# Will this change to a Trainium2 kernel pass its check?

The kernel runs 3 model parts in a row (swinl, vae, smol135) on the 8 cores of one Trainium2 chip. It is written with Tile and Bass and kept as a source tree under src/, which a build step joins into one file. The check builds it, runs it in the instruction-level simulator with the race detector on, and compares the outputs with a reference. The source before the change passes.

## The change

~~~diff
--- a/src/schedule.py
+++ b/src/schedule.py
@@ -21,13 +21,12 @@
     for i, one in enumerate(swinl_loads.mlp(k)):
         stream.issue(k, [one, *small[7 * i : 7 * i + 7]])
     stream.issue(k, [*vae_loads.first(k), *swinl_loads.down(k), *vae_loads.second(k)])
-    stream.issue(k, smol_loads.cache(k, "k"))
-    stream.issue(k, smol_loads.attention(k, (k.sem("gn2.in"), 16)))
-    stream.issue(k, smol_loads.cache(k, "v", (k.sem("x2r.in"), 16)))
+    stream.issue(k, smol_loads.cache(k, "k", (k.sem("gn1.in"), 16)))
+    stream.issue(k, smol_loads.attention(k, (k.sem("x2r.in"), 16)))
+    stream.issue(k, smol_loads.cache(k, "v"))
     stream.issue(k, smol_loads.mlp(k))
 def swinl(k):
     consts.make(k)
-    consts.turn(k, 0, 7)
     qkv.prepare(k)
     ln1.run(k)
     hand.prepare(k)
@@ -55,16 +54,16 @@
     hand.send(k)
     down.matmuls(k, 0, 1, 16, 24)
     down.evacuate(k, 0, 1)
-    down.matmuls(k, 1, 0, 0, 10)
+    down.matmuls(k, 1, 0, 0, 14)
     conv.first_norm(k)
     hand.edges(k)
     out.send(k, stage0, 0)
-    down.matmuls(k, 1, 0, 10, 12)
+    down.matmuls(k, 1, 0, 14, 16)
     conv.first(k)
     conv.statistics(k)
-    down.matmuls(k, 1, 0, 12, 15)
+    down.matmuls(k, 1, 0, 16, 19)
     conv.exchange_stats(k)
-    down.matmuls(k, 1, 0, 15, 24)
+    down.matmuls(k, 1, 0, 19, 24)
     down.evacuate(k, 1, 0)
     down.matmuls(k, 1, 1, 0, 24)
     conv.second_norm(k)
@@ -73,23 +72,23 @@
     conv.second(k)
     conv.residual(k)
     prep.rotation(k)
-    free = (k.sem("x2.dve"), 8)
     for chunk, bank in enumerate((0, 1, 6, 7)):
-        prep.turn_keys(k, chunk, bank, free)
+        prep.turn_keys(k, chunk, bank, (k.sem("x2.dve"), 8))
     prep.turn_keys(k, 4, 0, (k.sem("keys.act"), 1))
+    prep.turn_keys(k, 5, 1, (k.sem("keys.dve"), 1))
+    query.norm(k)
     query.rows_of_x2(k)
-    query.norm(k)
     query.project(k)
     attend.scores(k)
-    prep.turn_keys(k, 5, 4)
-    prep.turn_keys(k, 6, 5)
+    attend.softmax(k)
+    prep.turn_keys(k, 6, 4)
+    prep.turn_keys(k, 7, 5)
+    prep.turn_keys(k, 8, 4, (k.sem("keys.act"), 4))
     attend.mix(k)
     vout.run(k)
     vout.send(k, stage1)
 def smol135(k):
     smol_qkv.tokens(k)
-    prep.turn_keys(k, 7, 0)
-    prep.turn_keys(k, 8, 1)
     smol_qkv.norm(k)
     smol_qkv.project(k)
     smol_qkv.rotate(k)
@@ -118,7 +117,7 @@
 FIRST_TOO = FIRST_ONLY | {
     f"smol.{n}" for n in ("kc", "vc", "w_qk", "w_v", "w_o", "w_gu", "w_dn", "onesf", "maskL", "maskR", "own", "sel", "rot", "xo", "q2", "p")
 }
-SECOND_TOO = {"smol.kc", "vae.y1", "vae.identf", "ident", "vecs", "mhalf"}
+SECOND_TOO = {"vae.y1", "vae.identf", "ident", "vecs", "mhalf"}
 def run(tc, ins, outs):
     k = Ctx(tc, ins, outs)
     stage0 = tc.nc.dram_tensor("y0_stage", [1280, 768], BF)
--- a/src/smol135/qkv.py
+++ b/src/smol135/qkv.py
@@ -62,8 +62,6 @@
     k.pe.wait_ge(k.sem("smol.rot"), 6)
     k.pe.wait_ge(k.sem("tiles.act"), v.MVT + 2)
     k.pe.wait_ge(k.sem("tiles.dve"), v.MVT + 2)
-    k.pe.wait_ge(k.sem("keys.act"), 5)
-    k.pe.wait_ge(k.sem("keys.dve"), 4)
     for odd in (0, 1):
         rows = slice(64 * odd, 64 * odd + 64)
         heads = t["smol.qkT"][rows].rearrange("p m b -> p (m b)")
--- a/src/swinl/ln1.py
+++ b/src/swinl/ln1.py
@@ -24,15 +24,17 @@
     for i, n in enumerate(c.ROWS):
         k.act.wait_ge(stats, 3 * (i + 1))
         norms.rstd(k, rs[:n, i, 0:1], mv[:n, i, 1:2], t["eps"][:n], power, 2 * (i + 1))
+    k.pe.wait_ge(k.sem("consts"), 2)
     for i, n in enumerate(c.ROWS):
-        pe.warm(k, k.bank[c.B_Q], 4 if i == 0 else 2)
+        pe.warm(k, k.bank[c.B_Q], 8 if i == 0 else 1)
         k.pe.wait_ge(normed, i + 1)
         for kt in range(c.KT):
             out = k.bank16[kt][:, 128 * i : 128 * i + n]
             last = k.pe.transpose(out, xn[:n, i, kt :: c.KT], t["ident"][:n, :n])
             if i == 2:
                 last.then_inc(turned, 1)
-    pe.warm(k, k.bank[c.B_Q], 4)
+    consts.turn(k, 0, c.B_K)
+    pe.warm(k, k.bank[c.B_Q], 3)
     k.dve.wait_ge(*landed(k, c.L_GB))
     k.dve.tensor_copy(t["swinl.gbf"], t["swinl.gb"]).then_inc(k.sem("prep"), 1)
     k.dve.wait_ge(k.sem("prep"), 3)
--- a/src/vae/attend.py
+++ b/src/vae/attend.py
@@ -16,9 +16,8 @@
             )
             if ci == c.KT - 1:
                 last.then_inc(k.sem("vattn.scores"), 1)
-def mix(k):
-    t = k.t
-    p, pT, rows, mx, sm, mix = (t[f"vae.{n}"] for n in ("p", "pT", "x2rows", "mx", "sm", "mix"))
+def softmax(k):
+    p, mx, sm = (k.t[f"vae.{n}"] for n in ("p", "mx", "sm"))
     s = k.sem("vattn.dve")
     for half in (0, 1):
         k.dve.wait_ge(k.sem("vattn.scores"), half + 1)
@@ -35,6 +34,9 @@
     k.dve.tensor_tensor(sm[: c.Q, 2:3], sm[: c.Q, 0:1], sm[: c.Q, 1:2], ALU.add).then_inc(s, 1)
     k.dve.wait_ge(s, 4)
     k.dve.reciprocal(sm[: c.Q, 3:4], sm[: c.Q, 2:3]).then_inc(s, 1)
+def mix(k):
+    t, s = k.t, k.sem("vattn.dve")
+    p, pT, rows, sm, mix = (t[f"vae.{n}"] for n in ("p", "pT", "x2rows", "sm", "mix"))
     k.pe.wait_ge(k.sem("tiles.dve"), c.QKT + 2)
     k.pe.wait_ge(k.sem("tiles.act"), c.QKT + 2)
     for r in range(8):
@@ -49,8 +51,8 @@
     k.dve.wait_ge(k.sem("vattn.turned"), 2)
     k.dve.tensor_copy(flat[: c.OWN, 4 * c.Q :], k.bank16[c.B_PT[1]][: c.OWN, : 4 * c.Q]).then_inc(k.sem("vattn.pT_dve"), 1)
     k.pe.wait_ge(k.sem("x2r.in"), 16)
-    k.pe.wait_ge(k.sem("keys.act"), 4)
-    k.pe.wait_ge(k.sem("keys.dve"), 3)
+    k.pe.wait_ge(k.sem("keys.act"), 5)
+    k.pe.wait_ge(k.sem("keys.dve"), 4)
     for r in range(8):
         k.pe.wait_ge(k.sem("vattn.pT" if r < 4 else "vattn.pT_dve"), 1)
         for half in (0, 1):
--- a/src/vae/query.py
+++ b/src/vae/query.py
@@ -41,7 +41,6 @@
     exchange.gather(k, t["vae.x2rows"][: c.OWN], t["vae.x2r"][: c.OWN], k.sem("x2r.in"), k.sem("sent"))
 def norm(k):
     groupnorm.affine(k, 2, "gn3", vec(k, "vae_g_at", 0, 4), vec(k, "vae_b_at", 0, 4), k.bank[c.B_GROUP3], c.EPS)
-    pe.warm(k, k.bank[c.B_QK[1]], 4)
 def project(k):
     t = k.t
     on_dve, on_act, on_pe = k.sem("tiles.dve"), k.sem("tiles.act"), k.sem("tiles.pe")
@@ -50,6 +49,7 @@
     k.dve.wait_ge(k.sem("gn3"), groupnorm.DONE)
     k.act.wait_ge(k.sem("gn3"), groupnorm.DONE)
     k.act.wait_ge(k.sem("x2.shared"), 1)
+    k.dve.wait_ge(k.sem("x2.shared"), 1)
     for kt in range(c.KT):
         if kt % 2:
             k.act.activation(hq[:, kt], t["vae.x2q"][:, kt], ACT.Identity, bias=d[:, kt : kt + 1], scale=a[:, kt : kt + 1]).then_inc(on_act, 1)
@@ -58,7 +58,7 @@
     k.pe.wait_ge(*landed(k, c.L_Q))
     k.pe.wait_ge(k.sem("x2.dve"), 8)
     k.pe.wait_ge(k.sem("keys.act"), 3)
-    k.pe.wait_ge(k.sem("keys.dve"), 2)
+    k.pe.wait_ge(k.sem("keys.dve"), 3)
     by_input(k, t["vae.w_q"], hq, c.B_Q, c.HQ)
     for co in range(c.KT):
         src = k.bank[c.B_Q[co]][:, : c.Q]
~~~

## Review

The diff changes src/schedule.py most: the waits of the cache and attention loads, query.norm before query.rows_of_x2, turn_keys chunks 5 to 8, and the removal of smol.kc from SECOND_TOO. The question for this reading: what stands before and after each moved call in src/schedule.py?

~~~text
$ cat -n src/schedule.py | sed -n '1,80p'
1	from concourse import mybir
2	from src.common import consts, exchange, stream
3	from src.common.ctx import Ctx
4	from src.common.dt import BF
5	from src.smol135 import ffn, mix, prep, scores
6	from src.smol135 import loads as smol_loads
7	from src.smol135 import qkv as smol_qkv
8	from src.swinl import attn, down, ln1, ln2, mixx, out, qkv, up, wo
9	from src.swinl import loads as swinl_loads
10	from src.swinl.config import B_VECS
11	from src.vae import attend, conv, hand, query, vout
12	from src.vae import loads as vae_loads
13	def load(k):
14	    stream.issue(k, [*swinl_loads.first_norm(k), *consts.loads(k, 0), *swinl_loads.value_bias(k)], k.act)
15	    swinl_loads.inputs(k)
16	    stream.issue(k, swinl_loads.attention(k))
17	    swinl_loads.own_rows(k)
18	    consts.clear(k)
19	    small = [*consts.loads(k, 1), *swinl_loads.rows(k), *vae_loads.rows(k)]
20	    k.sp.wait_ge(k.sem("prep"), 1)
21	    for i, one in enumerate(swinl_loads.mlp(k)):
22	        stream.issue(k, [one, *small[7 * i : 7 * i + 7]])
23	    stream.issue(k, [*vae_loads.first(k), *swinl_loads.down(k), *vae_loads.second(k)])
24	    stream.issue(k, smol_loads.cache(k, "k"))
25	    stream.issue(k, smol_loads.attention(k, (k.sem("gn2.in"), 16)))
26	    stream.issue(k, smol_loads.cache(k, "v", (k.sem("x2r.in"), 16)))
27	    stream.issue(k, smol_loads.mlp(k))
28	def swinl(k):
29	    consts.make(k)
30	    consts.turn(k, 0, 7)
31	    qkv.prepare(k)
32	    ln1.run(k)
33	    hand.prepare(k)
34	    prep.constants(k)
35	    consts.residual_tiles(k)
36	    qkv.first(k)
37	    attn.run(k)
38	    mixx.send(k, "attn.mixed")
39	    hand.pads(k)
40	    consts.turn(k, 1, B_VECS)
41	    consts.keep(k, 1, B_VECS)
42	    query.turn_weights(k)
43	    wo.group(k, 2)
44	    ln2.statistics(k)
45	    ln2.turn(k)
46	    up.run(k)
47	    k.act.preload_act_table_set(conv.ROOT)
48	    down.matmuls(k, 0, 0, 0, 24)
49	    down.evacuate(k, 0, 0)
50	def vae(k, stage0, stage1):
51	    down.matmuls(k, 0, 1, 0, 4)
52	    hand.transposes(k)
53	    hand.keep(k)
54	    down.matmuls(k, 0, 1, 4, 16)
55	    hand.send(k)
56	    down.matmuls(k, 0, 1, 16, 24)
57	    down.evacuate(k, 0, 1)
58	    down.matmuls(k, 1, 0, 0, 10)
59	    conv.first_norm(k)
60	    hand.edges(k)
61	    out.send(k, stage0, 0)
62	    down.matmuls(k, 1, 0, 10, 12)
63	    conv.first(k)
64	    conv.statistics(k)
65	    down.matmuls(k, 1, 0, 12, 15)
66	    conv.exchange_stats(k)
67	    down.matmuls(k, 1, 0, 15, 24)
68	    down.evacuate(k, 1, 0)
69	    down.matmuls(k, 1, 1, 0, 24)
70	    conv.second_norm(k)
71	    down.evacuate(k, 1, 1)
72	    out.send(k, stage0, 1)
73	    conv.second(k)
74	    conv.residual(k)
75	    prep.rotation(k)
76	    free = (k.sem("x2.dve"), 8)
77	    for chunk, bank in enumerate((0, 1, 6, 7)):
78	        prep.turn_keys(k, chunk, bank, free)
79	    prep.turn_keys(k, 4, 0, (k.sem("keys.act"), 1))
80	    query.rows_of_x2(k)
~~~

The diff moves query.norm ahead of query.rows_of_x2, drops a pe.warm from norm and adds a DVE wait on x2.shared in src/vae/query.py. The question for this reading: who increments x2.shared, gn3 and x2r.in, and which banks and engines do rows_of_x2, norm and project use?

~~~text
$ cat -n src/vae/query.py | sed -n '1,80p'
1	from src.common import exchange, groupnorm, pe
2	from src.common.consts import vec
3	from src.common.dt import ACT, ALU, BF
4	from src.common.stream import landed
5	from src.vae import config as c
6	def turn_weights(k):
7	    w, wT = k.t["vae.w_k"], k.t["vae.w_kT"]
8	    k.pe.wait_ge(*landed(k, c.L_K))
9	    k.pe.wait_ge(k.sem("attn.exp"), 30)
10	    k.pe.wait_ge(k.sem("attn.copy_act"), 6)
11	    for co in range(c.KT):
12	        bank = k.bank16[c.B_KT[co % 2]]
13	        if co >= 2:
14	            k.pe.wait_ge(k.sem("kT.act"), co - 1)
15	        for ci in range(c.KT):
16	            last = k.pe.transpose(bank[:, 128 * ci : 128 * (ci + 1)], w[:, ci, 128 * co : 128 * (co + 1)], k.t["ident"])
17	        last.then_inc(k.sem("kT.pe"), 1)
18	        k.act.wait_ge(k.sem("kT.pe"), co + 1)
19	        k.act.copy(wT[:, co], bank[:, :512]).then_inc(k.sem("kT.act"), 1)
20	def rows_of_x2(k):
21	    t = k.t
22	    x2q, identf = t["vae.x2q"], t["vae.identf"]
23	    shared = t["vae.tails"][:, 7].bitcast(BF).rearrange("p (k n) -> p k n", k=c.KT)
24	    k.dve.wait_ge(k.sem("tail.in"), 16)
25	    k.dve.tensor_copy(x2q[:, :, c.OWN :], shared).then_inc(k.sem("x2.shared"), 1)
26	    k.pe.wait_ge(k.sem("x2.shared"), 1)
27	    k.pe.wait_ge(k.sem("x2.dve"), 7)
28	    k.pe.wait_ge(k.sem("conv2.act"), 4)
29	    k.pe.wait_ge(*landed(k, c.L_ROWS))
30	    for half in (0, 1):
31	        bank = k.bank[c.B_RES[half]][: c.Q, :256]
32	        for kt in (2 * half, 2 * half + 1):
33	            cols = slice(128 * (kt % 2), 128 * (kt % 2) + 128)
34	            last = k.pe.matmul(bank[:, cols], x2q[:, kt], identf, start=kt % 2 == 0, stop=False, skip_group_check=True)
35	        last.then_inc(k.sem("x2r.pe"), 1)
36	    pe.warm(k, k.bank[c.B_QK[1]], 3)
37	    for half in (0, 1):
38	        k.act.wait_ge(k.sem("x2r.pe"), half + 1)
39	        k.act.copy(t["vae.x2r"][:, 256 * half : 256 * half + 256][: c.OWN], k.bank[c.B_RES[half]][: c.OWN, :256]).then_inc(k.sem("x2r.act"), 1)
40	    k.pool.wait_ge(k.sem("x2r.act"), 2)
41	    exchange.gather(k, t["vae.x2rows"][: c.OWN], t["vae.x2r"][: c.OWN], k.sem("x2r.in"), k.sem("sent"))
42	def norm(k):
43	    groupnorm.affine(k, 2, "gn3", vec(k, "vae_g_at", 0, 4), vec(k, "vae_b_at", 0, 4), k.bank[c.B_GROUP3], c.EPS)
44	    pe.warm(k, k.bank[c.B_QK[1]], 4)
45	def project(k):
46	    t = k.t
47	    on_dve, on_act, on_pe = k.sem("tiles.dve"), k.sem("tiles.act"), k.sem("tiles.pe")
48	    a, d = t["vae.a"][:, 2], t["vae.d"][:, 2]
49	    hq, qT, qk = t["vae.hq"], t["vae.qT"], t["vae.qkT"]
50	    k.dve.wait_ge(k.sem("gn3"), groupnorm.DONE)
51	    k.act.wait_ge(k.sem("gn3"), groupnorm.DONE)
52	    k.act.wait_ge(k.sem("x2.shared"), 1)
53	    for kt in range(c.KT):
54	        if kt % 2:
55	            k.act.activation(hq[:, kt], t["vae.x2q"][:, kt], ACT.Identity, bias=d[:, kt : kt + 1], scale=a[:, kt : kt + 1]).then_inc(on_act, 1)
56	        else:
57	            k.dve.tensor_scalar(hq[:, kt], t["vae.x2q"][:, kt], a[:, kt : kt + 1], d[:, kt : kt + 1], ALU.mult, ALU.add).then_inc(on_dve, 1)
58	    k.pe.wait_ge(*landed(k, c.L_Q))
59	    k.pe.wait_ge(k.sem("x2.dve"), 8)
60	    k.pe.wait_ge(k.sem("keys.act"), 3)
61	    k.pe.wait_ge(k.sem("keys.dve"), 2)
62	    by_input(k, t["vae.w_q"], hq, c.B_Q, c.HQ)
63	    for co in range(c.KT):
64	        src = k.bank[c.B_Q[co]][:, : c.Q]
65	        if co % 2:
66	            k.act.wait_ge(on_pe, co + 1)
67	            k.act.activation(qT[:, co], src, ACT.Identity, bias=vec(k, "vae_b_q", co)).then_inc(on_act, 1)
68	        else:
69	            k.dve.wait_ge(on_pe, co + 1)
70	            k.dve.tensor_scalar(qT[:, co], src, vec(k, "vae_b_q", co), None, ALU.add).then_inc(on_dve, 1)
71	    k.pe.wait_ge(k.sem("kT.act"), 4)
72	    k.pe.wait_ge(on_dve, c.QT + 1)
73	    k.pe.wait_ge(on_act, c.QT + 1)
74	    by_input(k, t["vae.w_kT"], qT, c.B_QK, c.QT)
75	    for ci in range(c.KT):
76	        src = k.bank[c.B_QK[ci]][:, : c.Q]
77	        if ci % 2:
78	            k.act.wait_ge(on_pe, 4 + ci + 1)
79	            k.act.mul(qk[:, ci], src, a[:, ci : ci + 1]).then_inc(on_act, 1)
80	        else:
~~~

Line 25 of src/vae/query.py raises x2.shared on DVE after tail.in, lines 50 and 51 wait for gn3 on DVE and ACT, and line 52 waits for x2.shared on ACT. Hazards named: engine order around groupnorm.affine, banks of query against turn_keys, loads into smol.kc. The call on line 43 points to src/common/groupnorm.py; what does affine do on each engine, and what does it wait for?

~~~text
$ cat -n src/common/groupnorm.py | sed -n '1,60p'
1	from src.common import exchange
2	from src.common.dt import ACT, ALU, AX
3	GROUPS = 8
4	PACKED, DONE = 5, 11
5	def pack(k, n, tag, stats, bank):
6	    t = k.t
7	    m2, su = t["vae.m2"][:, n], t["vae.su"][:, n]
8	    dve, s = k.dve, k.sem(tag)
9	    parts = stats.rearrange("p k (e f) -> p k e f", f=3)
10	    means, spread = parts[:, :, :, 1], parts[:, :, :, 2]
11	    dve.tensor_tensor(m2, means, means, ALU.mult).then_inc(s, 1)
12	    dve.tensor_tensor(su[:, 0], means[:, :, 0], means[:, :, 1], ALU.add).then_inc(s, 1)
13	    dve.wait_ge(s, 1)
14	    dve.scalar_tensor_tensor(m2, spread, 1.0 / 48, m2, ALU.mult, ALU.add).then_inc(s, 1)
15	    dve.wait_ge(s, 3)
16	    dve.tensor_tensor(su[:, 1], m2[:, :, 0], m2[:, :, 1], ALU.add).then_inc(s, 1)
17	    k.pe.wait_ge(s, 4)
18	    out = bank[:GROUPS, 0:8]
19	    k.pe.matmul(out, t["vae.group"], su.rearrange("p two k -> p (two k)"), start=True, stop=True).then_inc(k.sem("gn.pe"), 1)
20	    dve.wait_ge(k.sem("gn.pe"), 2 * n + 1)
21	    dve.tensor_copy(t["vae.row"][:GROUPS, n], out).then_inc(s, 1)
22	    k.pool.wait_ge(s, PACKED)
23	    exchange.gather(k, t["vae.allrows"][:GROUPS, n], t["vae.row"][:GROUPS, n], k.sem(f"{tag}.in"), k.sem("sent"))
24	def affine(k, n, tag, gain, beta, bank, eps):
25	    t = k.t
26	    me, t1, rs = (t[f"vae.{x}"][:GROUPS, n] for x in ("me", "t1", "rs"))
27	    mg, a, d = (t[f"vae.{x}"][:, n] for x in ("mg", "a", "d"))
28	    dve, s = k.dve, k.sem(tag)
29	    dve.wait_ge(k.sem(f"{tag}.in"), 16)
30	    dve.tensor_reduce(me, t["vae.allrows"][:GROUPS, n].rearrange("p r f -> p f r"), AX.X, ALU.add).then_inc(s, 1)
31	    mean, square = me[:, 0:4], me[:, 4:8]
32	    dve.wait_ge(s, 6)
33	    dve.tensor_tensor(t1, mean, mean, ALU.mult).then_inc(s, 1)
34	    dve.wait_ge(s, 7)
35	    dve.scalar_tensor_tensor(t1, square, eps, t1, ALU.add, ALU.subtract).then_inc(s, 1)
36	    root = rs[:, 0:4]
37	    k.act.wait_ge(s, 8)
38	    k.act.activation(root, t1, ACT.Ln).then_inc(k.sem("gn.power"), 1)
39	    k.act.wait_ge(k.sem("gn.power"), 2 * n + 1)
40	    k.act.activation(root, root, ACT.Exp, scale=-0.5).then_inc(k.sem("gn.power"), 1)
41	    dve.wait_ge(k.sem("gn.power"), 2 * n + 2)
42	    dve.tensor_tensor(rs[:, 4:8], mean, root, ALU.mult).then_inc(s, 1)
43	    out = bank[:, 0:8]
44	    k.pe.wait_ge(s, 9)
45	    k.pe.matmul(out, t["vae.spread"][:GROUPS], rs, start=True, stop=True).then_inc(k.sem("gn.pe"), 1)
46	    dve.wait_ge(k.sem("gn.pe"), 2 * n + 2)
47	    dve.tensor_tensor(a, out[:, 0:4], gain, ALU.mult)
48	    dve.tensor_tensor(mg, out[:, 4:8], gain, ALU.mult).then_inc(s, 1)
49	    dve.wait_ge(s, 10)
50	    dve.tensor_tensor(d, beta, mg, ALU.subtract).then_inc(s, 1)
~~~

src/schedule.py lines 76 to 79 call prep.turn_keys with explicit banks and waits, and the diff re-banks chunks 5 to 8. The question for this grep: where are the bank constants, the keys semaphores, turn_keys and smol.kc named over src/, and with which values?

~~~text
$ grep -rnE '^ *B_[A-Z0-9]+ *=|^ *B_[A-Z0-9, B_]+ = |keys\.(act|dve|pe)|def turn_keys|smol\.kc\b|smol\.kT' src
src/swinl/config.py:18:B_Q, B_K, B_V = 6, 7, (3, 4, 5)
src/swinl/config.py:19:B_S, B_PT, B_MIX = (0, 1, 2, 5), (3, 4), (6, 7)
src/swinl/config.py:20:B_WO = ((7, 2), (5, 0))
src/swinl/config.py:21:B_VECS = 3
src/swinl/config.py:22:B_LN2 = ((4, 3), (6, 1))
src/swinl/config.py:23:B_UP = (7, 2, 5, 0)
src/swinl/config.py:24:B_DOWN = ((4, 5), (6, 7))
src/vae/query.py:60:    k.pe.wait_ge(k.sem("keys.act"), 3)
src/vae/query.py:61:    k.pe.wait_ge(k.sem("keys.dve"), 2)
src/vae/config.py:11:B_HAND, B_GROUP = 0, 1
src/vae/config.py:12:B_C1, B_C2 = (2, 3, 4, 5), (0, 1, 6, 7)
src/vae/config.py:13:B_KT = (1, 4)
src/vae/config.py:14:B_RES = (2, 3)
src/vae/config.py:15:B_GROUP3 = 4
src/vae/config.py:16:B_Q, B_QK = (0, 1, 6, 7), (4, 5, 0, 1)
src/vae/config.py:17:B_S, B_PT, B_MIX, B_MT, B_V = (6, 7), (0, 1), (4, 5), (6, 7), (0, 1, 4, 5)
src/vae/attend.py:52:    k.pe.wait_ge(k.sem("keys.act"), 4)
src/vae/attend.py:53:    k.pe.wait_ge(k.sem("keys.dve"), 3)
src/schedule.py:79:    prep.turn_keys(k, 4, 0, (k.sem("keys.act"), 1))
src/schedule.py:121:SECOND_TOO = {"smol.kc", "vae.y1", "vae.identf", "ident", "vecs", "mhalf"}
src/smol135/config.py:12:B_X, B_MS, B_QK, B_ROT, B_S = 4, 5, 6, (0, 1), 7
src/smol135/config.py:13:B_MX, B_MB, B_MIX, B_SUM, B_NEW = 4, 5, 2, 3, 6
src/smol135/config.py:14:B_MT, B_O, B_MS2, B_GU, B_DN, B_OUT = 0, 1, 4, 5, (6, 7), (2, 3)
src/smol135/plan.py:6:        ("smol.kc", [6, 22, 64], BF, "down", "scores"),
src/smol135/scores.py:6:    kc = t["smol.kc"].rearrange("p q (i two) e -> p q i (two e)", two=2)
src/smol135/scores.py:10:    k.pe.wait_ge(k.sem("keys.act"), 5)
src/smol135/scores.py:11:    k.pe.wait_ge(k.sem("keys.dve"), 4)
src/smol135/qkv.py:65:    k.pe.wait_ge(k.sem("keys.act"), 5)
src/smol135/qkv.py:66:    k.pe.wait_ge(k.sem("keys.dve"), 4)
src/smol135/prep.py:54:def turn_keys(k, chunk, bank, *waits):
src/smol135/prep.py:55:    kc = k.t["smol.kc"].rearrange("p q (i two) e -> p (q i) (two e)", two=2)
src/smol135/prep.py:61:    last.then_inc(k.sem("keys.pe"), 1)
src/smol135/prep.py:64:        k.dve.wait_ge(k.sem("keys.pe"), chunk + 1)
src/smol135/prep.py:65:        k.dve.tensor_copy(out, src).then_inc(k.sem("keys.dve"), 1)
src/smol135/prep.py:67:        k.act.wait_ge(k.sem("keys.pe"), chunk + 1)
src/smol135/prep.py:68:        k.act.copy(out, src).then_inc(k.sem("keys.act"), 1)
~~~

groupnorm.affine waits for gn3.in on DVE (line 29) and multiplies into the given bank (line 45), which src/vae/config.py line 15 sets to bank 4; turn_keys 6 to 8 reuse banks 4 and 5, still to be closed by parity. The question for this grep: who sets and awaits consts, gn1.in, gn2.in, gn3.in, x2r.in, x2.shared and tail.in?

~~~text
$ grep -rnE '"consts"|gn[123]\.in|\.in"\)|"gn[123]"|x2r\.in|x2\.shared|tail\.in|_TOO|swinl\.gbf|\("prep"\)' src
src/swinl/attn.py:78:    k.pe.wait_ge(k.sem("consts"), 3)
src/swinl/plan.py:7:        ("swinl.w_down", [24, 768], BF, "start", "gn2"),
src/swinl/plan.py:27:        ("swinl.x1", [2, 768], F32, "wo", "gn2"),
src/swinl/plan.py:30:        ("swinl.hidT", [24, 160], BF, "up", "gn2"),
src/swinl/plan.py:42:        ("swinl.row_down", [768], BF, "start", "gn2"),
src/swinl/plan.py:62:        ("swinl.gbf", [2, 6], F32, "ln1", "ln1"),
src/swinl/wo.py:19:        k.pe.wait_ge(k.sem("prep"), 5)
src/swinl/qkv.py:49:    k.dve.memset(k.t["swinl.qbd"], 0.0).then_inc(k.sem("prep"), 1)
src/swinl/qkv.py:61:    k.dve.tensor_scalar(k.t["swinl.bqs"], vec(k, "swinl_b_q", 0, 3), c.SCALE, None, ALU.mult).then_inc(k.sem("prep"), 1)
src/swinl/qkv.py:62:    k.dve.wait_ge(k.sem("prep"), 2)
src/swinl/qkv.py:63:    k.act.wait_ge(k.sem("prep"), 2)
src/swinl/qkv.py:64:    k.act.wait_ge(k.sem("prep"), 6)
src/swinl/out.py:7:        move = exchange.transfer(arm, 0, engines, [(stage[first : first + n, :], k.t["swinl.y0"][:n, part])], k.sem("y0.in"))
src/swinl/out.py:13:            k.sp.wait_ge(k.sem("y0.in"), 8 * 2 * 8)
src/swinl/ln1.py:23:    k.act.wait_ge(k.sem("consts"), 1)
src/swinl/ln1.py:37:    k.dve.tensor_copy(t["swinl.gbf"], t["swinl.gb"]).then_inc(k.sem("prep"), 1)
src/swinl/ln1.py:38:    k.dve.wait_ge(k.sem("prep"), 3)
src/swinl/ln1.py:40:        src, (gain, bias) = k.bank16[kt][:, : c.WIN], (t["swinl.gbf"][:, i, kt : kt + 1] for i in (0, 1))
src/swinl/ln1.py:42:            k.act.wait_ge(k.sem("prep"), 3)
src/vae/vout.py:56:        move = exchange.transfer(arm, 0, engines, [(rows, k.t["vae.y1"][: c.OWN])], k.sem("y1.in"))
src/vae/vout.py:63:            k.sp.wait_ge(k.sem("y1.in"), 8 * 8)
src/vae/query.py:24:    k.dve.wait_ge(k.sem("tail.in"), 16)
src/vae/query.py:25:    k.dve.tensor_copy(x2q[:, :, c.OWN :], shared).then_inc(k.sem("x2.shared"), 1)
src/vae/query.py:26:    k.pe.wait_ge(k.sem("x2.shared"), 1)
src/vae/query.py:41:    exchange.gather(k, t["vae.x2rows"][: c.OWN], t["vae.x2r"][: c.OWN], k.sem("x2r.in"), k.sem("sent"))
src/vae/query.py:43:    groupnorm.affine(k, 2, "gn3", vec(k, "vae_g_at", 0, 4), vec(k, "vae_b_at", 0, 4), k.bank[c.B_GROUP3], c.EPS)
src/vae/query.py:50:    k.dve.wait_ge(k.sem("gn3"), groupnorm.DONE)
src/vae/query.py:51:    k.act.wait_ge(k.sem("gn3"), groupnorm.DONE)
src/vae/query.py:52:    k.act.wait_ge(k.sem("x2.shared"), 1)
src/vae/hand.py:47:    groupnorm.pack(k, 0, "gn1", t["vae.stats"][:, 0], k.bank[c.B_GROUP])
src/vae/hand.py:49:    exchange.gather(k, t["vae.edges"], t["vae.edge"], k.sem("hand.in"), k.sem("sent"))
src/vae/hand.py:52:    k.pool.wait_ge(k.sem("hand.in"), 16)
src/vae/plan.py:17:        ("vae.edges", [8, 8], F32, "start", "gn1"),
src/vae/plan.py:44:        ("vae.me", [3, 8], F32, "gn1", "query"),
src/vae/plan.py:45:        ("vae.t1", [3, 4], F32, "gn1", "query"),
src/vae/plan.py:46:        ("vae.rs", [3, 8], F32, "gn1", "query"),
src/vae/plan.py:47:        ("vae.mg", [3, 4], F32, "gn1", "query"),
src/vae/plan.py:48:        ("vae.a", [3, 4], F32, "gn1", "vout"),
src/vae/plan.py:49:        ("vae.d", [3, 4], F32, "gn1", "vout"),
src/vae/conv.py:29:    groupnorm.affine(k, 0, "gn1", vec(k, "vae_g_r1", 0, 4), vec(k, "vae_b_r1", 0, 4), k.bank[c.B_GROUP], c.EPS)
(70 lines in all)
~~~

The diff moves consts.turn from src/schedule.py line 30 into src/swinl/ln1.py with a new wait on consts. The question for this reading: which tiles does consts.turn write, on which engines and with which semaphores, and where does ident become ready?

~~~text
$ cat -n src/common/consts.py | sed -n '1,80p'
1	from src.common.dt import ALU, BF
2	from src.common.stream import landed, ring
3	EARLY = [("swinl_b_q", 3), ("swinl_b_k", 3)]
4	LATE = [
5	    ("swinl_g_m", 6), ("swinl_b_m", 6), ("swinl_b_up", 24), ("vae_g_r1", 4), ("vae_b_r1", 4),
6	    ("vae_g_r2", 4), ("vae_b_r2", 4), ("vae_b_c2c", 4), ("vae_g_at", 4), ("vae_b_at", 4), ("vae_b_q", 4), ("vae_b_v", 4),
7	    ("smol135_g_a", 5), ("smol135_g_m", 5), ("smol135_cos", 1), ("smol135_sin", 1),
8	]
9	L_EARLY = (14, 16 * len(EARLY))
10	L_LATE = (14, L_EARLY[1] + 16 * (len(LATE) + 2))
11	ROWS = [sum(n for _, n in part) for part in (EARLY, LATE)]
12	COLUMN, at_ = {}, 0
13	for name_, n_ in EARLY + LATE:
14	    COLUMN[name_], at_ = at_, at_ + n_
15	def vec(k, name, i=0, n=1):
16	    return k.t["vecs"][:, COLUMN[name] + i : COLUMN[name] + i + n]
17	def loads(k, part):
18	    tag, rows, out, row = (L_EARLY, L_LATE)[part], k.t[f"vecrows{part}"], [], 0
19	    wait = [(ring(k, L_EARLY[0]), L_EARLY[1])] if part else []
20	    for name, n in (EARLY, LATE)[part]:
21	        src = k.ins[name]
22	        flat = src[:, :].rearrange("o c -> (o c)") if len(src.shape) == 2 else src[:]
23	        size = flat.shape[0]
24	        if size == 32:
25	            out.append((tag, rows[row : row + 1, :].rearrange("o (q c) -> o q c", q=4), flat.rearrange("(o q c) -> o q c", o=1, q=1).to_broadcast([1, 4, 32])))
26	        else:
27	            full = size // 128
28	            out.append((tag, rows[row : row + full, :], flat[: 128 * full].rearrange("(r c) -> r c", c=128), *wait))
29	            if full < n:
30	                out.append((tag, rows[row + full : row + n, : size - 128 * full], flat[128 * full :].rearrange("(r c) -> r c", r=1)))
31	        row, wait = row + n, []
32	    return out
33	def make(k):
34	    t, pool, done = k.t, k.pool, k.sem("consts")
35	    steps = k.sem("consts.steps")
36	    pool.memset(t["ident"], 0.0).then_inc(steps, 1)
37	    pool.memset(t["flip"], 0.0).then_inc(steps, 1)
38	    pool.memset(t["ones"], 1.0)
39	    pool.memset(t["warm"], 0.0)
40	    pool.memset(t["eps"], 1e-5)
41	    pool.memset(t["mhalf"], -0.5).then_inc(done, 1)
42	    pool.wait_ge(steps, 1)
43	    pool.affine_select(t["ident"], t["ident"], [[-1, 128]], ALU.not_equal, 1.0, base=0, channel_multiplier=1).then_inc(done, 1)
44	    pool.wait_ge(steps, 2)
45	    flip = t["flip"].rearrange("p (j u) -> p j u", j=4)
46	    pool.affine_select(flip, flip, [[-32, 4], [1, 32]], ALU.not_equal, 1.0, base=-31, channel_multiplier=1).then_inc(done, 1)
47	def clear(k):
48	    k.dve.memset(k.t["vecrows1"], 0.0).then_inc(k.sem("prep"), 1)
49	def turn(k, part, bank):
50	    rows = ROWS[part]
51	    k.pe.wait_ge(k.sem("consts"), 2)
52	    k.pe.wait_ge(*landed(k, (L_EARLY, L_LATE)[part]))
53	    k.pe.transpose(k.bank16[bank][:, :rows], k.t[f"vecrows{part}"][:rows, :], k.t["ident"][:rows, :rows]).then_inc(k.sem("vecs"), 1)
54	def keep(k, part, bank):
55	    rows, first = ROWS[part], part * ROWS[0]
56	    k.dve.wait_ge(k.sem("vecs"), 2 * part + 1)
57	    k.dve.tensor_copy(k.t["vecs"][:, first : first + rows], k.bank16[bank][:, :rows]).then_inc(k.sem("vecs"), 1)
58	def residual_tiles(k):
59	    k.dve.wait_ge(k.sem("consts"), 2)
60	    for tile, n in ((k.t["swinl.addA"], 96), (k.t["swinl.addB"], 64)):
61	        k.dve.tensor_copy(tile[:n], k.t["ident"][:n, :n])
62	        k.dve.memset(tile[n : n + 1], 1.0).then_inc(k.sem("prep"), 1)
~~~

Line 121 of src/schedule.py lists smol.kc in SECOND_TOO, which the diff drops, while lines 24 to 27 feed the load stream. The question for this reading: how does src/schedule.py use these sets, and what is the rest of the order of calls?

~~~text
$ cat -n src/schedule.py | sed -n '80,150p'
80	    query.rows_of_x2(k)
81	    query.norm(k)
82	    query.project(k)
83	    attend.scores(k)
84	    prep.turn_keys(k, 5, 4)
85	    prep.turn_keys(k, 6, 5)
86	    attend.mix(k)
87	    vout.run(k)
88	    vout.send(k, stage1)
89	def smol135(k):
90	    smol_qkv.tokens(k)
91	    prep.turn_keys(k, 7, 0)
92	    prep.turn_keys(k, 8, 1)
93	    smol_qkv.norm(k)
94	    smol_qkv.project(k)
95	    smol_qkv.rotate(k)
96	    scores.matmuls(k)
97	    scores.softmax(k)
98	    smol_qkv.values(k)
99	    mix.matmuls(k)
100	    mix.gather(k)
101	    k.act.preload_act_table_set(conv.SILU)
102	    ffn.project(k)
103	    ffn.norm(k)
104	    ffn.hidden(k)
105	    ffn.down(k)
106	    ffn.total(k)
107	def finish(k):
108	    for _, rank in exchange.arms(k.pool):
109	        k.pool.wait_ge(k.sem("sent"), mixx.sent(rank) + 8 * 16 + 4 * 8)
110	def store(tc, *pairs):
111	    tc.no_sync_barrier()
112	    for arm in tc.SwitchCoreId([mybir.EngineType.SP], n=128):
113	        if arm.logical % 8 == 0:
114	            for out, src in pairs:
115	                tc.nc.sync.dma_start(out, src)
116	    tc.no_sync_barrier()
117	FIRST_ONLY = {f"smol.{n}" for n in ("i2", "sign", "cosin")}
118	FIRST_TOO = FIRST_ONLY | {
119	    f"smol.{n}" for n in ("kc", "vc", "w_qk", "w_v", "w_o", "w_gu", "w_dn", "onesf", "maskL", "maskR", "own", "sel", "rot", "xo", "q2", "p")
120	}
121	SECOND_TOO = {"smol.kc", "vae.y1", "vae.identf", "ident", "vecs", "mhalf"}
122	def run(tc, ins, outs):
123	    k = Ctx(tc, ins, outs)
124	    stage0 = tc.nc.dram_tensor("y0_stage", [1280, 768], BF)
125	    stage1 = tc.nc.dram_tensor("y1_stage", [768, 512], BF)
126	    first = [ap for name, ap in k.t.items() if not name.startswith("smol.") or name in FIRST_TOO] + k.bank + [stage0[:, :], stage1[:, :]]
127	    second = [ap for name, ap in k.t.items() if name.startswith("smol.") and name not in FIRST_ONLY or name in SECOND_TOO] + k.bank
128	    with tc.tile_critical(done={(k.sem("vout.y1_act"), 1): first, (k.sem("vout.y1_dve"), 1): first}):
129	        load(k)
130	        swinl(k)
131	        vae(k, stage0, stage1)
132	        out.arrived(k)
133	    store(tc, (outs[0][:, :], stage0[:, :]))
134	    with tc.tile_critical(done={(k.sem("y2.act"), 1): second, (k.sem("y2.dve"), 1): second}):
135	        smol135(k)
136	        finish(k)
137	        vout.arrived(k)
138	    store(tc, (outs[1][:, :], stage1[:, :]), (outs[2][:, :], k.t["smol.y2"][:16]))
~~~

consts.turn raises vecs on PE (line 53) and consts.keep waits for it on DVE (line 56); kc lies in both sets, since line 127 takes smol names anyway. Hazard: DVE blocked on vecs ahead of the work that the LN1 transposes need. The question for this reading: which engine does the LN1 norm, in which order, against the moved turn?

~~~text
$ cat -n src/swinl/ln1.py | sed -n '1,60p'
1	from src.common import consts, norms, pe
2	from src.common.dt import ACT, ALU
3	from src.common.stream import landed
4	from src.swinl import config as c
5	def run(k):
6	    t = k.t
7	    xw, xn, hT, st, mv, rs = (t[f"swinl.{n}"] for n in ("xw", "xn", "hT", "st", "mv", "rs"))
8	    stats, power, normed = k.sem("ln1.stats"), k.sem("ln1.power"), k.sem("ln1.normed")
9	    turned, on_act, on_dve = k.sem("ln1.turned"), k.sem("ln1.act"), k.sem("ln1.dve")
10	    def dve_normalize(i):
11	        n = c.ROWS[i]
12	        k.dve.wait_ge(power, 2 * (i + 1))
13	        norms.normalize(k, xn[:n, i], xw[:n, i], mv[:n, i, 0:1], rs[:n, i, 0:1]).then_inc(normed, 1)
14	    for i, n in enumerate(c.ROWS):
15	        k.dve.wait_ge(*landed(k, c.L_X[i]))
16	        norms.row_stats(k, st[:n, i], mv[:n, i], [xw[:n, i, 0:384], xw[:n, i, 384:768]], stats)
17	        k.dve.wait_ge(stats, 3 * i + 2)
18	        k.dve.bn_aggr(mv[:n, i], st[:n, i]).then_inc(stats, 1)
19	        if i:
20	            dve_normalize(i - 1)
21	    dve_normalize(2)
22	    k.act.preload_act_table_set("natural_log_exp_and_others")
23	    k.act.wait_ge(k.sem("consts"), 1)
24	    for i, n in enumerate(c.ROWS):
25	        k.act.wait_ge(stats, 3 * (i + 1))
26	        norms.rstd(k, rs[:n, i, 0:1], mv[:n, i, 1:2], t["eps"][:n], power, 2 * (i + 1))
27	    for i, n in enumerate(c.ROWS):
28	        pe.warm(k, k.bank[c.B_Q], 4 if i == 0 else 2)
29	        k.pe.wait_ge(normed, i + 1)
30	        for kt in range(c.KT):
31	            out = k.bank16[kt][:, 128 * i : 128 * i + n]
32	            last = k.pe.transpose(out, xn[:n, i, kt :: c.KT], t["ident"][:n, :n])
33	            if i == 2:
34	                last.then_inc(turned, 1)
35	    pe.warm(k, k.bank[c.B_Q], 4)
36	    k.dve.wait_ge(*landed(k, c.L_GB))
37	    k.dve.tensor_copy(t["swinl.gbf"], t["swinl.gb"]).then_inc(k.sem("prep"), 1)
38	    k.dve.wait_ge(k.sem("prep"), 3)
39	    for kt in range(c.KT):
40	        src, (gain, bias) = k.bank16[kt][:, : c.WIN], (t["swinl.gbf"][:, i, kt : kt + 1] for i in (0, 1))
41	        if kt % 2 == 0:
42	            k.act.wait_ge(k.sem("prep"), 3)
43	            k.act.wait_ge(turned, kt + 1)
44	            k.act.activation(hT[:, kt], src, ACT.Identity, bias=bias, scale=gain).then_inc(on_act, 1)
45	        else:
46	            k.dve.wait_ge(turned, kt + 1)
47	            k.dve.tensor_scalar(hT[:, kt], src, gain, bias, ALU.mult, ALU.add).then_inc(on_dve, 1)
48	    consts.keep(k, 0, c.B_K)
~~~

The grep showed src/swinl/qkv.py lines 49 and 61 to 64 working on prep and vecs on DVE and ACT, and schedule line 31 runs qkv.prepare ahead of ln1.run. The question for this reading: does prepare wait for vecs before the LN1 work, or only first afterwards, and what does the first use of bank 7 wait for?

~~~text
$ cat -n src/swinl/qkv.py | sed -n '40,110p'
40	    k.act.wait_ge(k.sem("qkv.pe"), at)
41	    kT, src = k.t["swinl.kT"][:, g], k.bank[c.B_K][:, : c.WIN]
42	    k.act.activation(kT[:, 64:], src, ACT.Identity, bias=vec(k, "swinl_b_k", g))
43	    k.act.activation(kT[:, :64], src[:, 256:], ACT.Identity, bias=vec(k, "swinl_b_k", g)).then_inc(k.sem("qkv.act"), 1)
44	def v_evacuate(k, i):
45	    k.dve.wait_ge(*landed(k, c.L_BV))
46	    k.dve.wait_ge(k.sem("qkv.pe"), 3 + i)
47	    k.dve.tensor_tensor(k.t["swinl.v"][:, i], k.bank[c.B_V[i]][:, : c.HALF], k.t["swinl.bv"], ALU.add).then_inc(k.sem("qkv.dve"), 1)
48	def prepare(k):
49	    k.dve.memset(k.t["swinl.qbd"], 0.0).then_inc(k.sem("prep"), 1)
50	def first(k):
51	    pe_ = k.pe
52	    for kt in range(c.KT):
53	        pe_.wait_ge(k.sem("ln1.dve" if kt % 2 else "ln1.act"), kt // 2 + 1)
54	    pe_.wait_ge(*landed(k, c.L_Q))
55	    q_matmuls(k, 0)
56	    pe_.wait_ge(*landed(k, c.L_K))
57	    pe_.wait_ge(k.sem("vecs"), 2)
58	    k_matmuls(k, 0)
59	    k.dve.wait_ge(k.sem("vecs"), 2)
60	    k.act.wait_ge(k.sem("vecs"), 2)
61	    k.dve.tensor_scalar(k.t["swinl.bqs"], vec(k, "swinl_b_q", 0, 3), c.SCALE, None, ALU.mult).then_inc(k.sem("prep"), 1)
62	    k.dve.wait_ge(k.sem("prep"), 2)
63	    k.act.wait_ge(k.sem("prep"), 2)
64	    k.act.wait_ge(k.sem("prep"), 6)
65	    q_evacuate(k, 0, k.act, 1)
66	    k_evacuate(k, 0, 2)
67	    q_evacuate(k, 0, k.dve, 1)
~~~

The DVE order closes the LN1 hazard: prepare only clears qbd, and keep on line 48 of src/swinl/ln1.py stays last, after the PE turn. Still open: attention loads now held until x2r.in, and the keys parity. The question for this reading: which tiles do cache and attention load, and where do their waits attach?

~~~text
$ cat -n src/smol135/loads.py | sed -n '1,60p'
1	from src.common.stream import ring
2	from src.smol135 import config as c
3	def split(tag, out, in_, *waits):
4	    return [
5	        (tag, out[:, :4], in_[:512].rearrange("(k p) m -> p k m", p=128), *waits),
6	        (tag, out[:64, 4], in_[512:]),
7	    ]
8	def cache(k, name, *waits):
9	    tag, old = (c.L_K, 16) if name == "k" else (c.L_V, 64)
10	    past = k.ins[f"smol135_{name}_past"][:, :, :, :].rearrange("b j (p n) e -> p (b j) (n e)", p=128)
11	    out = k.t[f"smol.{name}c"].rearrange("p q n e -> p q (n e)")
12	    return [(tag, out, past, (ring(k, tag[0]), old), (k.sem("up.pe"), 24), *waits)]
13	def attention(k, *waits):
14	    t, w, old = k.t, lambda name: k.ins[f"smol135_{name}"][:, :], lambda slot: (ring(k, slot), 16)
15	    return [
16	        *split(c.L_QK, t["smol.w_qk"][:, :, : c.DIM], w("w_q"), old(8), (k.sem("down.pe"), 4), *waits),
17	        *split(c.L_QK, t["smol.w_qk"][:, :, c.DIM :], w("w_k")),
18	        *split(c.L_WV, t["smol.w_v"], w("w_v"), old(9)),
19	        *split(c.L_O, t["smol.w_o"], w("w_o"), old(10)),
20	    ]
21	def mlp(k):
22	    t, w, old = k.t, lambda name: k.ins[f"smol135_{name}"][:, :], lambda slot: (ring(k, slot), 16)
23	    return [
24	        *split(c.L_GU, t["smol.w_gu"][:, :, : 2 * c.HID], w("w_gate"), old(11)),
25	        *split(c.L_GU, t["smol.w_gu"][:, :, 2 * c.HID :], w("w_up")),
26	        (c.L_DN, t["smol.w_dn"][: c.HID], w("w_down").rearrange("(k p) m -> p k m", p=c.HID), old(12)),
27	    ]
~~~

Lines 54 to 68 of src/smol135/prep.py, seen by grep, copy the key chunks on DVE or ACT with keys counts; prep.rotation runs ahead of x2r on the schedule. The question for this reading: which chunk goes to which engine and tile, and does rotation or constants wait for a load that now waits for x2r.in?

~~~text
$ cat -n src/smol135/prep.py | sed -n '1,70p'
1	from src.common.consts import vec
2	from src.common.dt import ALU
3	from src.common.stream import landed
4	from src.smol135 import config as c
5	def constants(k):
6	    t, pool, done, s = k.t, k.pool, k.sem("smol.consts"), k.sem("steps.smol")
7	    pool.memset(t["smol.onesf"], 1.0).then_inc(done, 1)
8	    pool.memset(t["smol.xo"], 0.0).then_inc(done, 1)
9	    pool.memset(t["smol.q2"], 0.0).then_inc(done, 1)
10	    pool.memset(t["smol.p"], 0.0)
11	    left, right = t["smol.maskL"][0:3], t["smol.maskR"][0:3]
12	    pool.memset(left, 0.0).then_inc(s, 1)
13	    pool.memset(right, c.FAR).then_inc(s, 1)
14	    pool.memset(t["smol.own"], 0.0).then_inc(s, 1)
15	    pool.memset(t["smol.sel"], 0.0).then_inc(s, 1)
16	    pool.wait_ge(s, 4)
17	    pool.affine_select(left, left, [[1, 128]], ALU.not_equal, 1.0, base=1, channel_multiplier=-1).then_inc(s, 1)
18	    pool.affine_select(right, right, [[1, c.ROWS]], ALU.is_ge, 0.0, base=c.HEADS, channel_multiplier=-c.HEADS).then_inc(s, 1)
19	    pool.wait_ge(s, 6)
20	    pool.affine_select(right, right, [[-1, c.ROWS]], ALU.is_ge, 0.0, base=-1, channel_multiplier=c.HEADS).then_inc(s, 1)
21	    pool.wait_ge(s, 7)
22	    pool.memset(left[0:1], 1.0).then_inc(done, 1)
23	    pool.memset(right[0:1], -c.FAR).then_inc(done, 1)
24	    own = t["smol.own"]
25	    for g in range(4):
26	        pool.affine_select(own, own, [[0, 6], [-1, c.ROWS]], ALU.not_equal, 1.0, base=-32 * g, channel_multiplier=1).then_inc(s, 1)
27	        pool.wait_ge(s, 8 + g)
28	    pool.affine_select(own, own, [[-3, 6], [1, c.ROWS]], ALU.is_ge, 0.0, base=0, channel_multiplier=0).then_inc(s, 1)
29	    pool.wait_ge(s, 12)
30	    pool.affine_select(own, own, [[3, 6], [-1, c.ROWS]], ALU.is_ge, 0.0, base=2, channel_multiplier=0).then_inc(done, 1)
31	    for r in range(8):
32	        pool.affine_select(t["smol.sel"], t["smol.sel"], [[-1, 16]], ALU.not_equal, 1.0, base=-16 * r, channel_multiplier=1).then_inc(s, 1)
33	        pool.wait_ge(s, 13 + r)
34	    pool.memset(t["smol.sign"], 1.0).then_inc(s, 1)
35	    pool.wait_ge(s, 21)
36	    for at, first in ((22, 32), (23, 96)):
37	        pool.memset(t["smol.sign"][first : first + 32], -1.0).then_inc(s, 1)
38	        pool.wait_ge(s, at)
39	    pool.memset(t["smol.cosin"], 0.0).then_inc(done, 1)
40	def rotation(k):
41	    t, s = k.t, k.sem("smol.rot")
42	    ident, i2, rot, cosin = t["ident"], t["smol.i2"], t["smol.rot"], t["smol.cosin"]
43	    k.dve.wait_ge(k.sem("consts"), 3)
44	    k.dve.wait_ge(k.sem("smol.consts"), 7)
45	    k.dve.tensor_tensor(i2, ident[:, :64], ident[:, 64:], ALU.add).then_inc(s, 1)
46	    k.dve.tensor_copy(cosin[:, 0:1], vec(k, "smol135_cos")).then_inc(s, 1)
47	    k.dve.tensor_tensor(cosin[:, 1:2], vec(k, "smol135_sin"), t["smol.sign"], ALU.mult).then_inc(s, 1)
48	    k.dve.wait_ge(s, 3)
49	    k.dve.tensor_scalar(rot, i2, cosin[:, 0:1], None, ALU.mult).then_inc(s, 1)
50	    k.dve.wait_ge(s, 4)
51	    for half in (0, 1):
52	        cols, other = slice(32 * half, 32 * half + 32), slice(32 - 32 * half, 64 - 32 * half)
53	        k.dve.scalar_tensor_tensor(rot[:, cols], i2[:, other], cosin[:, 1:2], rot[:, cols], ALU.mult, ALU.add).then_inc(s, 1)
54	def turn_keys(k, chunk, bank, *waits):
55	    kc = k.t["smol.kc"].rearrange("p q (i two) e -> p (q i) (two e)", two=2)
56	    lo, hi = 8 * chunk, min(8 * chunk + 8, c.BLOCKS)
57	    for wait in (landed(k, c.L_K), *waits):
58	        k.pe.wait_ge(*wait)
59	    for i in range(lo, hi):
60	        last = k.pe.transpose(k.bank16[bank][:, 128 * (i - lo) : 128 * (i - lo + 1)], kc[:, i], k.t["ident"])
61	    last.then_inc(k.sem("keys.pe"), 1)
62	    out, src = kc[:, lo:hi].rearrange("p i s -> p (i s)"), k.bank16[bank][:, : 128 * (hi - lo)]
63	    if chunk % 2:
64	        k.dve.wait_ge(k.sem("keys.pe"), chunk + 1)
65	        k.dve.tensor_copy(out, src).then_inc(k.sem("keys.dve"), 1)
66	    else:
67	        k.act.wait_ge(k.sem("keys.pe"), chunk + 1)
68	        k.act.copy(out, src).then_inc(k.sem("keys.act"), 1)
~~~

turn_keys alternates ACT for even chunks and DVE for odd ones and is in place; rotation waits for no load. Still open from the moved consts.turn: how long does src place vecrows0 against tiles born at ln1? From turn_keys 6 on bank 4: what qkT counts does attend await on PE?

~~~text
$ grep -rnE 'vecrows|"start", "(start|ln1|qkv)"|"ln1", "|\("vae\.(tails|x2q)"|QKT|vattn\.scores' src
src/swinl/plan.py:10:        ("swinl.w_v", [6, 384], BF, "start", "qkv"),
src/swinl/plan.py:15:        ("swinl.xw", [3, 768], BF, "start", "ln1"),
src/swinl/plan.py:16:        ("swinl.xn", [3, 768], BF, "ln1", "qkv"),
src/swinl/plan.py:17:        ("swinl.hT", [6, 320], BF, "ln1", "attn"),
src/swinl/plan.py:41:        ("swinl.bv", [384], BF, "start", "qkv"),
src/swinl/plan.py:43:        ("swinl.st", [3, 2, 6], F32, "ln1", "ln1"),
src/swinl/plan.py:44:        ("swinl.mv", [3, 2], F32, "ln1", "ln1"),
src/swinl/plan.py:45:        ("swinl.rs", [3, 2], F32, "ln1", "ln1"),
src/swinl/plan.py:58:        ("vecrows0", [128], BF, "start", "start"),
src/swinl/plan.py:59:        ("vecrows1", [128], BF, "start", "wo"),
src/swinl/plan.py:61:        ("swinl.gb", [2, 6], BF, "start", "ln1"),
src/swinl/plan.py:62:        ("swinl.gbf", [2, 6], F32, "ln1", "ln1"),
src/vae/config.py:18:HQ, QT, QKT, MIXT, MVT = 0, 2, 4, 6, 8
src/vae/plan.py:18:        ("vae.tails", [8, 32], F32, "start", "query"),
src/vae/plan.py:29:        ("vae.x2q", [4, 112], F32, "conv2", "vout"),
src/vae/attend.py:11:        k.pe.wait_ge(k.sem("tiles.act" if ci % 2 else "tiles.dve"), c.QKT + ci // 2 + 1)
src/vae/attend.py:18:                last.then_inc(k.sem("vattn.scores"), 1)
src/vae/attend.py:24:        k.dve.wait_ge(k.sem("vattn.scores"), half + 1)
src/vae/attend.py:38:    k.pe.wait_ge(k.sem("tiles.dve"), c.QKT + 2)
src/vae/attend.py:39:    k.pe.wait_ge(k.sem("tiles.act"), c.QKT + 2)
src/common/stages.py:2:    "start", "ln1", "qkv", "attn", "wo", "ln2", "up", "down",
src/common/consts.py:18:    tag, rows, out, row = (L_EARLY, L_LATE)[part], k.t[f"vecrows{part}"], [], 0
src/common/consts.py:48:    k.dve.memset(k.t["vecrows1"], 0.0).then_inc(k.sem("prep"), 1)
src/common/consts.py:53:    k.pe.transpose(k.bank16[bank][:, :rows], k.t[f"vecrows{part}"][:rows, :], k.t["ident"][:rows, :rows]).then_inc(k.sem("vecs"), 1)
~~~

The grep showed attend line 11 awaiting the qkT pieces one by one, by ci, which frees banks 4 and 5 once all are awaited. It also showed vecrows0 living only at start, with xn, hT, st, mv, rs and gbf born at ln1; no placement was printed, so that hazard is weighed as open. Does the changed kernel pass?

## Verdict

1. The change reorders key turns, gn3 norm and x2 rows, delays loads and moves consts.turn.
2. x2q: x2.shared (query.py:25) preceded affine's DVE chain for gn3; now it follows, so gn3 DONE no longer covers it. The added DVE wait, ACT's line 52 and PE's line 26 order the reads. affine (groupnorm.py:24-50) waits for no rows result, so those lines show no cycle.
3. Keys: even chunks copy on ACT, odd on DVE (prep.py:63-68). Chunk 5 reuses bank 1 after chunk 1; project's counts 3 and 3 cover chunks 0 to 5. Chunks 6 and 7 take banks 4 and 5 after attend.py:11 saw all qkT pieces; chunk 8 awaits ACT count 4, chunk 6. mix awaits 5 and 4 on PE, ahead of smol on PE.
4. Loads: issue order is unchanged; kc gains a wait, and attention's x2r.in wait stands ahead of v. That SP holds v behind it is likely; stream was not read. SECOND_TOO's kc is redundant (schedule.py:127).
5. consts.turn: keep stays last on DVE (ln1.py:48), so no cycle; bank 7 is awaited through vecs 2 (qkv.py:57).
6. Open, heaviest: vecrows0 dies at start (plan.py:58), yet is now read after the LN1 transposes. hT's writers wait for prep 3 and turned (DVE also for the L_GB load), none of which covers the moved turn. The xn and st writers showed no wait on the old turn either; placement was not read. Sharing with hT is judged unlikely: passes.

Forecast: passes.

## The check

~~~text
tile_stack_swinl_vae_smol135.py: 42 modules, 1973 lines
Relative error of output 0 in the simulator: 4.072e-03
Relative error of output 1 in the simulator: 4.733e-03
Relative error of output 2 in the simulator: 5.831e-03
1 passed
~~~

## What the pass rests on

The changed kernel passed; the output alone does not show which order carried it. The DVE wait on x2.shared in project is the first candidate, since gn3 no longer covers the copy of the shared columns. The question for this grep: does the race detector treat two dependent operations of one engine as ordered without a semaphore?

~~~text
$ grep -rnE 'same engine|same-engine|in-order|program order|pipelin.*race|race.*detector' docs
(library or docs, not printed)
~~~

The DVE wait on x2.shared in src/vae/query.py was added by the change next to an ACT wait of the same count. The question for this grep: which lines name x2.shared and x2q over the whole of src in the changed kernel, and does another DVE wait already cover the copy?

~~~text
$ grep -rnE 'x2\.shared|x2q' src
src/vae/query.py:22:    x2q, identf = t["vae.x2q"], t["vae.identf"]
src/vae/query.py:25:    k.dve.tensor_copy(x2q[:, :, c.OWN :], shared).then_inc(k.sem("x2.shared"), 1)
src/vae/query.py:26:    k.pe.wait_ge(k.sem("x2.shared"), 1)
src/vae/query.py:34:            last = k.pe.matmul(bank[:, cols], x2q[:, kt], identf, start=kt % 2 == 0, stop=False, skip_group_check=True)
src/vae/query.py:51:    k.act.wait_ge(k.sem("x2.shared"), 1)
src/vae/query.py:52:    k.dve.wait_ge(k.sem("x2.shared"), 1)
src/vae/query.py:55:            k.act.activation(hq[:, kt], t["vae.x2q"][:, kt], ACT.Identity, bias=d[:, kt : kt + 1], scale=a[:, kt : kt + 1]).then_inc(on_act, 1)
src/vae/query.py:57:            k.dve.tensor_scalar(hq[:, kt], t["vae.x2q"][:, kt], a[:, kt : kt + 1], d[:, kt : kt + 1], ALU.mult, ALU.add).then_inc(on_dve, 1)
src/vae/plan.py:29:        ("vae.x2q", [4, 112], F32, "conv2", "vout"),
src/vae/conv.py:63:    x2, stats = t["vae.x2q"][:, :, : c.OWN], t["vae.stats"][:, 2]
~~~

No other DVE wait on x2.shared stands in src; the grep in docs pointed to docs/trainium-docs/engines/02-vector-engine.md lines 325 to 354, on consecutive DVE operations and held instructions. The question for this reading: would tensor_scalar with two per-partition pointers be held behind the copy?

~~~text
$ cat -n docs/trainium-docs/engines/02-vector-engine.md | sed -n '320,358p'
(library or docs, not printed)
~~~

The copy writes x2q and tensor_scalar reads it, both from its first partition. With the wait in project taken away, does the detector report the shared columns?

The DVE wait on x2.shared in query.project guards the columns of x2q from c.OWN on. rows_of_x2 copies them on DVE, now after norm, so the gn3 count of 11 is reached before that copy and no longer vouches for it. Without the wait, tensor_scalar reads x2q on DVE for hq with no semaphore since the copy; the waits of PE and ACT on x2.shared do not cover DVE. The race detector should report a data race on x2q between copy and tensor_scalar.

~~~diff
--- a/src/vae/query.py
+++ b/src/vae/query.py
@@ -49,7 +49,6 @@
     k.dve.wait_ge(k.sem("gn3"), groupnorm.DONE)
     k.act.wait_ge(k.sem("gn3"), groupnorm.DONE)
     k.act.wait_ge(k.sem("x2.shared"), 1)
-    k.dve.wait_ge(k.sem("x2.shared"), 1)
     for kt in range(c.KT):
         if kt % 2:
             k.act.activation(hq[:, kt], t["vae.x2q"][:, kt], ACT.Identity, bias=d[:, kt : kt + 1], scale=a[:, kt : kt + 1]).then_inc(on_act, 1)
~~~

The build should succeed and the run should stop with a RaceCondition on vae.x2q: the DVE tensor_copy of src/vae/query.py line 25 against the DVE tensor_scalar that writes hq in project.

~~~text
tile_stack_swinl_vae_smol135.py: 42 modules, 1972 lines
E   concourse.bass_interp.WorkerRaceCondition: Worker process crashed during simulation: 1 (exit code 1), 2 (exit code 1), 4 (exit code 1), 5 (exit code 1), 7 (exit code 1), 8 (exit code 1)
E   Worker 1 raised bass_rust.RaceCondition: Single-core race (core 0)
E   READ(timed_kernel/vae_x2q_165) without proper synchronization with prior op WRITE(timed_kernel/vae_x2q_165) which is DVE instruction #201, but this READ is only synchronized with DVE instructions through #200.
E   Prior Instruction I-18986 : DVE TensorCopy wait:S[tail_in]>=16 out=[dt.float32@timed_kernel/vae_x2q_165_set+96:[[448, 128], [112, 4], [1, 16]]] in=[dt.bfloat16@timed_kernel/vae_tails_157_set+448:[[512, 128], [1, 64]]]  update:S[x2_shared]++1 layer=timed_kernel
E   Current Instruction I-19007 : DVE TensorScalarPtr wait:S[gn3]>=11 out=[dt.bfloat16@timed_kernel/vae_hq_168_set:[[448, 128], [1, 112]]] in=[dt.float32@timed_kernel/vae_x2q_165_set:[[448, 128], [1, 112]], dt.float32@timed_kernel/vae_a_184_set+8:[[12, 128], [1, 1]], dt.float32@timed_kernel/vae_d_185_set+8:[[12, 128], [1, 1]]] op0=AluOpType.mult reverse0=False op1=AluOpType.add reverse1=False apply_transpose=False is_tensor_scalar_addr=False is_scalar_tensor_tensor=False is_tensor_tensor_scan=False negate_second_output=False  update:S[tiles_dve]++1 layer=timed_kernel
E   Prior WRITE AP: PhysicalAccessPattern(ap=[[448, 128], [112, 4], [1, 16]], offset=96, dtype=dt.float32, dynamic_ap_info=None, memref='timed_kernel/vae_x2q_165', memsetref='timed_kernel/vae_x2q_165_set', shape_register=None, bass_ap=None)
E   Current READ AP: PhysicalAccessPattern(ap=[[448, 128], [1, 112]], offset=0, dtype=dt.float32, dynamic_ap_info=None, memref='timed_kernel/vae_x2q_165', memsetref='timed_kernel/vae_x2q_165_set', shape_register=None, bass_ap=None)
E   Shadow view of prior WRITE:1481
E   Shadow view of current READ:1482
E   Prior Instruction Traceback:
E     File "test_sim_stack_swinl_vae_smol135.py", line 1161, in test_tile_stack_swinl_vae_smol135
E       _rtest()
E     File "test_sim_stack_swinl_vae_smol135.py", line 867, in test_tile_stack_swinl_vae_smol135
E       _ret = tile_stack_swinl_vae_smol135_kernel(tc, ins, outs)
E     File "src/main.py:16, in tile_stack_swinl_vae_smol135_kernel
E       schedule__run(tc, ins, outs)
E     File "src/schedule.py:130, in schedule__run
E       schedule__vae(k, stage0, stage1)
E     File "src/schedule.py:80, in schedule__vae
E       vae_query__rows_of_x2(k)
E     File "src/vae/query.py:25, in vae_query__rows_of_x2
E       k.dve.tensor_copy(x2q[:, :, vae_config__OWN :], shared).then_inc(k.sem("x2.shared"), 1)
E   Current Instruction Traceback:
E     File "test_sim_stack_swinl_vae_smol135.py", line 1161, in test_tile_stack_swinl_vae_smol135
E       _rtest()
E     File "test_sim_stack_swinl_vae_smol135.py", line 867, in test_tile_stack_swinl_vae_smol135
E       _ret = tile_stack_swinl_vae_smol135_kernel(tc, ins, outs)
E     File "src/main.py:16, in tile_stack_swinl_vae_smol135_kernel
E       schedule__run(tc, ins, outs)
E     File "src/schedule.py:130, in schedule__run
E       schedule__vae(k, stage0, stage1)
E     File "src/schedule.py:81, in schedule__vae
E       vae_query__project(k)
E     File "src/vae/query.py:56, in vae_query__project
E       k.dve.tensor_scalar(hq[:, kt], t["vae.x2q"][:, kt], a[:, kt : kt + 1], d[:, kt : kt + 1], common_dt__ALU.mult, common_dt__ALU.add).then_inc(on_dve, 1)
E   caused by RuntimeError: in instruction I-19007: OpDebugInfo(OpDebugInfoData { op_name: None, tensorizer_id: None, filename: Some("tile_stack_swinl_vae_smol135.py"), lineno: Some(1693), bass_funcname: Some("vae_query__project"), kernel_name: Some("test_tile_stack_swinl_vae_smol135:timed_kernel"), 
E   (The other workers' errors are in this exception's `raised`, and on stderr.)
1 failed
~~~

## Why

In src/vae/query.py, rows_of_x2 copies the shared columns into vae.x2q on DVE and raises x2.shared. The change puts norm ahead of that copy, so the DVE instruction that brings gn3 to 11 now stands before it; the added DVE wait on x2.shared in project orders the tensor_scalar read after the copy. With that line removed, the run stopped with a RaceCondition on vae_x2q: the copy was DVE instruction #201, and the read was synchronized only through #200. The runs do not isolate the other moves.

To carry away: the DVE read of x2q held where project awaited on DVE a count raised by the copy or by a later DVE instruction, and failed where it awaited there only gn3, whose last count came from an instruction ahead of the copy.

Read before the verdict: src/schedule.py:1-80, src/vae/query.py:1-80, src/common/groupnorm.py:1-60, src/common/consts.py:1-80, src/schedule.py:80-150, src/swinl/ln1.py:1-60, src/swinl/qkv.py:40-110, src/smol135/loads.py:1-60, src/smol135/prep.py:1-70.
